# Will this change to a Trainium2 kernel pass its check?

The kernel runs 3 model parts in a row (switch, bloom560, glmedge) on the 8 cores of one Trainium2 chip. It is written with Tile and Bass and kept as a source tree under src/, which a build step joins into one file. The check builds it, runs it in the instruction-level simulator with the race detector on, and compares the outputs with a reference. The source before the change passes.

## The change

~~~diff
--- a/src/bloom560/sections.py
+++ b/src/bloom560/sections.py
@@ -86,7 +86,9 @@
         mlp.pick_rows(k, 0)
         gelu = mlp.up(k, 1)
         nc.scalar.preload_act_table_set(LN_EXP)
-        sums = glm_front.sum_rows(k, mlp.rows_down(k, mlp.pick_rows(k, 1, gelu)), lambda: mlp.down(k, 1, 0, range(4), gelu, start=True))
+        picked = mlp.pick_rows(k, 1, gelu)
+        mlp.down(k, 1, 0, range(2), gelu, start=True)
+        sums = glm_front.sum_rows(k, mlp.rows_down(k, picked), lambda: mlp.down(k, 1, 0, range(2, 4), gelu))
         finished(k, k.act, "ps", "hid2", "cols", "part2", "pq3")
         finished(k, k.dve, "pq3")
         up.multiply(range(2))
--- a/src/common/exchange.py
+++ b/src/common/exchange.py
@@ -14,6 +14,7 @@
 class Relay:
     def __init__(self, k, cc):
         self.k, self.cc, self.sems, self.leaving, self.moved = k, cc, list(cc.sems), [], []
+        self.sent, self.gone = self.take(2)
     def take(self, n):
         taken, self.sems = self.sems[:n], self.sems[n:]
         return taken
@@ -26,36 +27,40 @@
             for (out, in_), sem in zip(pairs, sems):
                 cc.wait_inc(sem, engines(back, in_).bit_count(), acquire=[out])
     def send(self, out, in_, **pattern):
-        local, sem = self.take(2)
-        self.cc.wait_inc(sem, self.cc.remote_dma_broadcast_einops(out, in_, remote_sem=sem, local_sem=local, **pattern), acquire=[out])
-        self.leaving.append((local, in_))
+        (sem,) = self.take(1)
+        self.cc.wait_inc(sem, self.cc.remote_dma_broadcast_einops(out, in_, remote_sem=sem, local_sem=self.sent, **pattern), acquire=[out])
+        self.leaving.append(in_)
     def settle(self):
-        for local, in_ in self.leaving:
-            self.cc.wait_inc(local, self.k.nc.gpsimd.remote_dma_broadcast_local_sem_inc, acquire_for_writing=[in_], block_collective=True)
+        if self.leaving:
+            inc = self.k.nc.gpsimd.remote_dma_broadcast_local_sem_inc * len(self.leaving)
+            self.cc.wait_inc(self.sent, inc, acquire_for_writing=self.leaving, block_collective=True)
         self.leaving = []
     def move(self, moves):
-        cc, sems, local = self.cc, self.take(len(moves)), self.take(len(moves))
+        n, cc = len(moves), self.cc
+        sems = self.take(min(n, 2))
         for arm in self.k.tc.SwitchCoreId([mybir.EngineType.Pool], n=128):
             rank = arm.logical % 8
             info = lambda of, r: get_cc_xor_peer_info(of, r, node_id_4=arm.node_id_4)
-            for i, (part, every, place) in enumerate(moves):
-                if rank:
-                    peer = info(arm.logical, rank)
-                    cc.remote_dma(place(rank), part, remote_sem=sems[i], local_sem=local[i], pid=peer.peer_pid, routing_id=peer.peer_routing_id, dma_engine_mask=engines(peer, part, i, len(moves)))
-                else:
-                    cc.wait_inc(sems[i], sum(engines(info(arm.logical ^ r, r), part, i, len(moves)).bit_count() for r in range(1, 8)), acquire=[every])
-        self.moved += [(sem, part, i, len(moves)) for i, ((part, _, _), sem) in enumerate(zip(moves, local))]
+            total = lambda i: sum(engines(info(arm.logical ^ r, r), moves[i][0], i, n).bit_count() for r in range(1, 8))
+            for i, (part, _, place) in enumerate(moves if rank else ()):
+                peer = info(arm.logical, rank)
+                cc.remote_dma(place(rank), part, remote_sem=sems[(i == n - 1) - 1], local_sem=self.gone, pid=peer.peer_pid, routing_id=peer.peer_routing_id, dma_engine_mask=engines(peer, part, i, n))
+            for sem, which in zip(sems, (range(n - 1), [n - 1])[-len(sems) :] if not rank else ()):
+                cc.wait_inc(sem, sum(map(total, which)), acquire=[moves[i][1] for i in which])
+        self.moved += [(part, i, n) for i, (part, _, _) in enumerate(moves)]
     def end(self):
         self.settle()
         for arm in self.k.tc.SwitchCoreId([mybir.EngineType.Pool], n=128) if self.moved else ():
             rank = arm.logical % 8
-            for sem, part, i, of in self.moved if rank else ():
-                mask = engines(get_cc_xor_peer_info(arm.logical, rank, node_id_4=arm.node_id_4), part, i, of)
-                self.cc.wait_inc(sem, mask.bit_count(), acquire_for_writing=[part])
+            if rank:
+                peer = get_cc_xor_peer_info(arm.logical, rank, node_id_4=arm.node_id_4)
+                left = sum(engines(peer, part, i, n).bit_count() for part, i, n in self.moved)
+                self.cc.wait_inc(self.gone, left, acquire_for_writing=[part for part, _, _ in self.moved])
 @contextmanager
-def relay(k, outs, moves, sends):
-    outs = outs + [every for _, every, _ in moves]
-    with k.tc.collective(replica_groups=CORES, shared_outs=outs, sems=len(outs) + sends + len(moves), stream="swap") as cc:
+def relay(k, outs, moves):
+    sems = len(outs) + sum(min(len(call), 2) for call in moves) + 2
+    outs = outs + [every for call in moves for _, every, _ in call]
+    with k.tc.collective(replica_groups=CORES, shared_outs=outs, sems=sems, stream="swap") as cc:
         to = Relay(k, cc)
         yield to
         to.end()
--- a/src/glmedge/config.py
+++ b/src/glmedge/config.py
@@ -1,5 +1,5 @@
 D, R, F = 2048, 1024, 768
 KT, FT = R // 128, F // 128
 EPS = 1e-6
-PIECES = (slice(0, 512), slice(512, 1024), slice(1024, 1536), slice(1536, 1792), slice(1792, 2048))
+PIECES = (slice(0, 512), slice(512, 1024), slice(1024, 1536), slice(1536, 2048))
 
--- a/src/glmedge/mlp.py
+++ b/src/glmedge/mlp.py
@@ -3,7 +3,7 @@
 from src.common.kernel import ACTF, ALU
 from src.common.order import finished
 from src.glmedge.config import FT, KT, PIECES
-BANKS = (2, 7, 3, 4, 5)
+BANKS = (2, 7, 3, 4)
 class Fold:
     def __init__(self, k, w):
         self.k, self.w, self.ticks = k, w, {}
--- a/src/glmedge/sections.py
+++ b/src/glmedge/sections.py
@@ -10,9 +10,9 @@
         act="ps gate3 x4 zeros",
         dve="ps gate3 hid3",
     ):
-        touch(k, act="y2_1 y2_3", dve="y2_0 y2_2 y2_4", spare=None)
+        touch(k, act="y2_1 y2_3", dve="y2_0 y2_2", spare=None)
         finished(k, k.act, "y2_1", "y2_3")
-        finished(k, k.dve, "y2_0", "y2_2", "y2_4")
+        finished(k, k.dve, "y2_0", "y2_2")
         k.nc.scalar.preload_act_table_set("silu_and_others")
         turned = mlp.turn(k)
         bloom_mlp.down(k, 0, 1, range(10, FT))
@@ -20,13 +20,13 @@
         finished(k, k.pe, "hid2", "pr_1", "wd2_2", "wd2_3")
         mlp.down(k, mlp.gate_up(k, turned))
 def finish(k):
-    with section(k, "glm_sum", pe="ps same16 parts3_0 parts3_1 parts3_2 parts3_3 parts3_4 pick3 y1b_0 y1b_1", act="ps zeros", dve="ps"):
+    with section(k, "glm_sum", pe="ps same16 parts3_0 parts3_1 parts3_2 parts3_3 pick3 y1b_0 y1b_1", act="ps zeros", dve="ps"):
         touch(k, spare=6)
         for n in range(2):
             mlp.residual(k, n)
             mlp.add_up(k, n)
-        for n in range(2, 5):
+        for n in range(2, 4):
             mlp.residual(k, n)
-        for n in range(2, 5):
+        for n in range(2, 4):
             mlp.add_up(k, n)
 
--- a/src/schedule.py
+++ b/src/schedule.py
@@ -26,7 +26,7 @@
         exchange(k, [(a.got2[:], a.mix2[:])], rearrange=HEADS)
         bloom.project(k)
         outs = [a.h3p[:], a.prq3[0:32, :], a.pr_0[:], a.x4n[:], a.pr_1[:]]
-        with relay(k, outs, y0.moves(), sends=1) as to:
+        with relay(k, outs, [y0.moves()]) as to:
             to.swap([(a.h3p[:], a.h3t[:])])
             to.move(y0.moves())
             bloom.neighbour(k)
@@ -39,7 +39,7 @@
         bloom.feed(k)
         on_rank0(k, y0.store)
         parts = [(getattr(a, f"parts3_{n}")[:], getattr(a, f"part3_{n}")[:]) for n in range(len(glm_mlp.PIECES))]
-        with relay(k, [out for out, _ in parts], y1.moves(0) + y1.moves(1) + y2.moves(), sends=len(parts)) as to:
+        with relay(k, [out for out, _ in parts], [y1.moves(0), y1.moves(1), y2.moves()]) as to:
             to.move(y1.moves(0))
             on_rank0(k, lambda: y1.store(0))
             glm.feed(k)
~~~

## Review

The diff alters the semaphores in src/common/exchange.py, the piece list of glmedge and the order of the down products in bloom560. What does the current Relay code in src/common/exchange.py look like, and who takes semaphores from it?

~~~text
$ cat -n src/common/exchange.py | sed -n '1,80p'
1	from contextlib import contextmanager
2	from concourse import mybir
3	from concourse.replica_groups import get_cc_xor_peer_info
4	from src.common.arena import BF
5	from src.common.kernel import CORES
6	def exchange(k, parts, **pattern):
7	    sent = k.nc.gpsimd.remote_dma_broadcast_local_sem_inc * len(parts)
8	    with k.tc.collective(replica_groups=CORES, shared_outs=[out for out, _ in parts], sems=len(parts) + 1) as cc:
9	        local, sems = cc.sems[0], cc.sems[1:]
10	        for (out, in_), sem in zip(parts, sems):
11	            inc = cc.remote_dma_broadcast_einops(out, in_, remote_sem=sem, local_sem=local, **pattern)
12	            cc.wait_inc(sem, inc, acquire=[out])
13	        cc.wait_inc(local, sent, acquire_for_writing=[in_ for _, in_ in parts], block_collective=True)
14	class Relay:
15	    def __init__(self, k, cc):
16	        self.k, self.cc, self.sems, self.leaving, self.moved = k, cc, list(cc.sems), [], []
17	    def take(self, n):
18	        taken, self.sems = self.sems[:n], self.sems[n:]
19	        return taken
20	    def swap(self, pairs):
21	        cc, sems = self.cc, self.take(len(pairs))
22	        for arm in self.k.tc.SwitchCoreId([mybir.EngineType.Pool], n=128):
23	            peer, back = (get_cc_xor_peer_info(x, 1, node_id_4=arm.node_id_4) for x in (arm.logical, arm.logical ^ 1))
24	            for (out, in_), sem in zip(pairs, sems):
25	                cc.remote_dma(out, in_, remote_sem=sem, pid=peer.peer_pid, routing_id=peer.peer_routing_id, dma_engine_mask=engines(peer, in_))
26	            for (out, in_), sem in zip(pairs, sems):
27	                cc.wait_inc(sem, engines(back, in_).bit_count(), acquire=[out])
28	    def send(self, out, in_, **pattern):
29	        local, sem = self.take(2)
30	        self.cc.wait_inc(sem, self.cc.remote_dma_broadcast_einops(out, in_, remote_sem=sem, local_sem=local, **pattern), acquire=[out])
31	        self.leaving.append((local, in_))
32	    def settle(self):
33	        for local, in_ in self.leaving:
34	            self.cc.wait_inc(local, self.k.nc.gpsimd.remote_dma_broadcast_local_sem_inc, acquire_for_writing=[in_], block_collective=True)
35	        self.leaving = []
36	    def move(self, moves):
37	        cc, sems, local = self.cc, self.take(len(moves)), self.take(len(moves))
38	        for arm in self.k.tc.SwitchCoreId([mybir.EngineType.Pool], n=128):
39	            rank = arm.logical % 8
40	            info = lambda of, r: get_cc_xor_peer_info(of, r, node_id_4=arm.node_id_4)
41	            for i, (part, every, place) in enumerate(moves):
42	                if rank:
43	                    peer = info(arm.logical, rank)
44	                    cc.remote_dma(place(rank), part, remote_sem=sems[i], local_sem=local[i], pid=peer.peer_pid, routing_id=peer.peer_routing_id, dma_engine_mask=engines(peer, part, i, len(moves)))
45	                else:
46	                    cc.wait_inc(sems[i], sum(engines(info(arm.logical ^ r, r), part, i, len(moves)).bit_count() for r in range(1, 8)), acquire=[every])
47	        self.moved += [(sem, part, i, len(moves)) for i, ((part, _, _), sem) in enumerate(zip(moves, local))]
48	    def end(self):
49	        self.settle()
50	        for arm in self.k.tc.SwitchCoreId([mybir.EngineType.Pool], n=128) if self.moved else ():
51	            rank = arm.logical % 8
52	            for sem, part, i, of in self.moved if rank else ():
53	                mask = engines(get_cc_xor_peer_info(arm.logical, rank, node_id_4=arm.node_id_4), part, i, of)
54	                self.cc.wait_inc(sem, mask.bit_count(), acquire_for_writing=[part])
55	@contextmanager
56	def relay(k, outs, moves, sends):
57	    outs = outs + [every for _, every, _ in moves]
58	    with k.tc.collective(replica_groups=CORES, shared_outs=outs, sems=len(outs) + sends + len(moves), stream="swap") as cc:
59	        to = Relay(k, cc)
60	        yield to
61	        to.end()
62	def on_rank0(k, work, *engines):
63	    for arm in k.tc.SwitchCoreId([mybir.EngineType.SP, *engines], n=128):
64	        if arm.logical % 8 == 0:
65	            work()
66	def engines(peer, part, i=0, of=1):
67	    bits = [1 << b for b in range(16) if peer.peer_dma_mask >> b & 1]
68	    n = max(1, min(part.shape[0] // 4, len(bits)))
69	    if n < len(bits):
70	        n = min(n, len(bits) // min(of, 4))
71	    first = n * i % len(bits)
72	    return sum(bits[first : first + n])
73	class Rows:
74	    def __init__(self, k, tiles, out):
75	        rows, at, self.k, self.parts = out[:, :].rearrange("(b r j) f -> b r j f", b=4, r=8), 0, k, []
76	        for tile in tiles:
77	            n = tile.shape[1]
78	            self.parts.append((tile, k.nc.dram_tensor(f"{tile.name}_all", [4, 8, 32, n], BF), rows[:, :, :, at : at + n]))
79	            at += n
80	    def own(self):
~~~

Relay hands one local semaphore to each send and each move before the change; after it sent and gone are shared within one relay. Lines 20 to 47 show the takers. In what order does src/schedule.py call swap, move, send and settle, and what lies between them?

~~~text
$ cat -n src/schedule.py | sed -n '1,80p'
1	from concourse import mybir
2	from src.bloom560 import sections as bloom
3	from src.common.exchange import Blocks, Rows, exchange, on_rank0, relay
4	from src.glmedge import mlp as glm_mlp
5	from src.glmedge import sections as glm
6	from src.switch import sections as switch
7	from src.switch.fallback import fallback, read_flag
8	HEADS, ROWS = "R p S t -> S p R t", "R (S j) a f -> S (R j) a f"
9	def run(k):
10	    a = k.a
11	    y0, y1 = Rows(k, [a.y0b], k.outs[0]), Rows(k, [a.y1b_0, a.y1b_1], k.outs[1])
12	    y2 = Blocks(k, glm_mlp.pieces(k), a.y2all, k.outs[2])
13	    with k.tc.manual_schedule():
14	        switch.attend(k)
15	        exchange(k, [(a.got1a[0:64], a.mix1a[0:64]), (a.got1b[64:128], a.mix1b[64:128])], rearrange=HEADS)
16	        switch.dispatch(k)
17	        exchange(k, [(a.sent_in[:], a.sent[:])], rearrange=ROWS, sizes=dict(j=16))
18	        switch.expert(k)
19	        exchange(k, [(a.back_in[:], a.back[:])], rearrange=ROWS, sizes=dict(j=16))
20	        fallback(k, read_flag(k))
21	        bloom.begin(k)
22	        quarters = enumerate((a.zall2_0, a.zall2_1, a.zall2_2, a.zall2_3))
23	        exchange(k, [(out[:].rearrange("p r k t -> p r (k t)"), a.z2t[:, b, :, :].rearrange("p k t -> p (k t)")) for b, out in quarters], repeat="R p f -> S p R f")
24	        bloom.attend(k)
25	        y0.own()
26	        exchange(k, [(a.got2[:], a.mix2[:])], rearrange=HEADS)
27	        bloom.project(k)
28	        outs = [a.h3p[:], a.prq3[0:32, :], a.pr_0[:], a.x4n[:], a.pr_1[:]]
29	        with relay(k, outs, y0.moves(), sends=1) as to:
30	            to.swap([(a.h3p[:], a.h3t[:])])
31	            to.move(y0.moves())
32	            bloom.neighbour(k)
33	            to.swap([(a.prq3[0:32, :], a.pq3[32:64, :])])
34	            to.swap([(a.pr_0[:], a.pp_0[:])])
35	            bloom.rows(k)
36	            to.send(a.x4n[:], a.z4[1:32:2, :], repeat="R j f -> S (R j) f")
37	            to.settle()
38	            to.swap([(a.pr_1[:], a.pp_1[:])])
39	        bloom.feed(k)
40	        on_rank0(k, y0.store)
41	        parts = [(getattr(a, f"parts3_{n}")[:], getattr(a, f"part3_{n}")[:]) for n in range(len(glm_mlp.PIECES))]
42	        with relay(k, [out for out, _ in parts], y1.moves(0) + y1.moves(1) + y2.moves(), sends=len(parts)) as to:
43	            to.move(y1.moves(0))
44	            on_rank0(k, lambda: y1.store(0))
45	            glm.feed(k)
46	            to.move(y1.moves(1))
47	            on_rank0(k, lambda: (y1.store(1), y1.own()))
48	            for part in parts:
49	                to.send(*part, rearrange="R (S j) f -> S (R j) f", sizes=dict(j=16))
50	            glm.finish(k)
51	            y2.own()
52	            to.move(y2.moves())
53	        on_rank0(k, y2.store, mybir.EngineType.Activation)
~~~

The schedule calls move with y0.moves(), y1.moves(0), y1.moves(1) and y2.moves(). In the new move a part with i equal to n-1 signals sems[0] and the others signal sems[-1], while for two semaphores the wait pairs sems[0] with range(n-1): a swapped pairing to weigh. How many moves does each call return?

~~~text
$ cat -n src/common/exchange.py | sed -n '73,150p'
73	class Rows:
74	    def __init__(self, k, tiles, out):
75	        rows, at, self.k, self.parts = out[:, :].rearrange("(b r j) f -> b r j f", b=4, r=8), 0, k, []
76	        for tile in tiles:
77	            n = tile.shape[1]
78	            self.parts.append((tile, k.nc.dram_tensor(f"{tile.name}_all", [4, 8, 32, n], BF), rows[:, :, :, at : at + n]))
79	            at += n
80	    def own(self):
81	        for tile, _, rows in self.parts:
82	            self.k.nc.sync.dma_start(out=rows[:, 0, :, :], in_=tile[:])
83	    def moves(self, i=0):
84	        tile, every, _ = self.parts[i]
85	        return [(tile[:], every[:, :, :, :], lambda rank: every[:, rank, :, :])]
86	    def store(self, i=0):
87	        _, every, rows = self.parts[i]
88	        pieces = lambda rows: rows.rearrange("r j f -> r (j f)").rearrange("r (c e) -> c r e", e=2048)
89	        sync = self.k.nc.sync
90	        if len(self.parts) > 1:
91	            out, in_ = (x.rearrange("b r j f -> (r j) b f") for x in (rows[:, 1:, :, :], every[:, 1:, :, :]))
92	            sync.dma_start(out=out, in_=in_)
93	            return
94	        for b in range(4):
95	            sync.dma_start(out=pieces(rows[b, 1:, :, :]), in_=pieces(every[b, 1:, :, :]))
96	class Blocks:
97	    def __init__(self, k, pieces, every, out):
98	        self.k, self.pieces, self.every, self.out = k, pieces, every, out
99	    def own(self):
100	        for piece, cols in self.pieces:
101	            self.k.nc.sync.dma_start(out=self.out[0:16, cols], in_=piece)
102	    def moves(self):
103	        place = lambda cols: lambda rank: self.every[16 * rank : 16 * rank + 16, cols]
104	        return [(piece, self.every[:, cols], place(cols)) for piece, cols in self.pieces]
105	    def store(self):
106	        last = self.pieces[-1][1]
107	        for cols in (slice(0, last.start), last):
108	            self.k.nc.scalar.dma_start(out=self.out[16:, cols], in_=self.every[16:, cols])
~~~

Blocks.moves returns one entry per piece, so y2.moves() has four with the new PIECES, and Rows.moves returns one. For four, parts 0 to 2 signal sems[1] and part 3 signals sems[0], while the waits are reversed. The Relay class waits through cc.wait_inc, at lines 27, 30, 34, 46 and 54 of src/common/exchange.py. Where does the library define wait_inc?

~~~text
$ grep -rnE 'def wait_inc|def remote_dma\b|def remote_dma_broadcast_local_sem_inc|remote_dma_broadcast_local_sem_inc *[:=]' lib/concourse
(library or docs, not printed)
~~~

src/schedule.py passes glm_mlp.pieces(k) and len(glm_mlp.PIECES). Where are PIECES, BANKS, parts3, part3 and y2 tiles bound to the piece list, over the whole of src/?

~~~text
$ grep -rnE 'PIECES|BANKS|parts3_|part3_|y2_|y2all|pieces\(' src
src/bloom560/mlp.py:6:BANKS = ((None, 2, 7, 3), (4, 5, 6, 3))
src/bloom560/mlp.py:10:    for g, number in enumerate(BANKS[side]):
src/schedule.py:12:    y2 = Blocks(k, glm_mlp.pieces(k), a.y2all, k.outs[2])
src/schedule.py:41:        parts = [(getattr(a, f"parts3_{n}")[:], getattr(a, f"part3_{n}")[:]) for n in range(len(glm_mlp.PIECES))]
src/common/exchange.py:95:            sync.dma_start(out=pieces(rows[b, 1:, :, :]), in_=pieces(every[b, 1:, :, :]))
src/glmedge/config.py:4:PIECES = (slice(0, 512), slice(512, 1024), slice(1024, 1536), slice(1536, 1792), slice(1792, 2048))
src/glmedge/sections.py:13:        touch(k, act="y2_1 y2_3", dve="y2_0 y2_2 y2_4", spare=None)
src/glmedge/sections.py:14:        finished(k, k.act, "y2_1", "y2_3")
src/glmedge/sections.py:15:        finished(k, k.dve, "y2_0", "y2_2", "y2_4")
src/glmedge/sections.py:23:    with section(k, "glm_sum", pe="ps same16 parts3_0 parts3_1 parts3_2 parts3_3 parts3_4 pick3 y1b_0 y1b_1", act="ps zeros", dve="ps"):
src/glmedge/mlp.py:5:from src.glmedge.config import FT, KT, PIECES
src/glmedge/mlp.py:6:BANKS = (2, 7, 3, 4, 5)
src/glmedge/mlp.py:55:    for n, cols in enumerate(PIECES):
src/glmedge/mlp.py:56:        out = a.bank(BANKS[n])[:, 0 : cols.stop - cols.start]
src/glmedge/mlp.py:62:        c(copy(getattr(a, f"part3_{n}")[:], out), by=2)
src/glmedge/mlp.py:63:        finished(k, c, f"part3_{n}", before=1)
src/glmedge/mlp.py:66:def pieces(k):
src/glmedge/mlp.py:67:    return [(getattr(k.a, f"y2_{n}")[rows(n), :], cols) for n, cols in enumerate(PIECES)]
src/glmedge/mlp.py:69:    return k.a.bank(n % 2)[rows(n), 0 : PIECES[n].stop - PIECES[n].start]
src/glmedge/mlp.py:71:    cols, y1b = slice(PIECES[n].start % 1024, (PIECES[n].stop - 1) % 1024 + 1), (k.a.y1b_0, k.a.y1b_1)
src/glmedge/mlp.py:75:    tick = k.pe(nc.tensor.matmul(total(k, n), a.same16[:], getattr(a, f"parts3_{n}")[:], start=False, stop=True))
src/glmedge/mlp.py:78:    c(copy(getattr(a, f"y2_{n}")[rows(n), :], total(k, n)), by=2)
src/glmedge/mlp.py:79:    finished(k, c, f"y2_{n}", before=1)
src/glmedge/plan.py:2:from src.glmedge.config import PIECES
src/glmedge/plan.py:6:    **stack(A0 + 22_016, *((f"part3_{n}", [p.stop - p.start], BF) for n, p in enumerate(PIECES))),
src/glmedge/plan.py:7:    **stack(WU2 + 16_384, *((f"parts3_{n}", [p.stop - p.start], BF) for n, p in enumerate(PIECES)), end=WU2 + 24_576),
src/glmedge/plan.py:11:    **stack(WU2 + 24_576, ("y2all", [2048], BF), *((f"y2_{n}", [p.stop - p.start], BF) for n, p in enumerate(PIECES))),
src/glmedge/load.py:1:def load_pieces(k, name, tile, pieces):
src/glmedge/load.py:7:    load_pieces(k, "gate", k.a.w3g, pieces)
src/glmedge/load.py:9:    load_pieces(k, "up", k.a.w3u, range(8))
~~~

Open hazards: reversed pairing, shared local counts, bank 5 dropped, and the reordered down products. How do lines 50 to 80 of src/glmedge/mlp.py use banks, rows and y2?

~~~text
$ cat -n src/glmedge/mlp.py | sed -n '1,80p'
1	from src.common.arena import BF
2	from src.common.columns import eight
3	from src.common.kernel import ACTF, ALU
4	from src.common.order import finished
5	from src.glmedge.config import FT, KT, PIECES
6	BANKS = (2, 7, 3, 4, 5)
7	class Fold:
8	    def __init__(self, k, w):
9	        self.k, self.w, self.ticks = k, w, {}
10	    def multiply(self, tiles=range(KT), on_dve=False):
11	        k, s, v, w = self.k, self.k.nc.scalar, self.k.nc.vector, self.w
12	        for t in tiles:
13	            x, g = w[:, 0, t, :], eight(k.a, "glmedge_g_m", t)
14	            self.ticks[t] = (k.dve, k.dve(v.tensor_scalar_mul(x, x, g))) if on_dve else (k.act, k.act(s.activation(x, x, ACTF.Copy, scale=g)))
15	    def add(self, tiles=range(KT), done=0):
16	        k, v, w = self.k, self.k.nc.vector, self.w
17	        for t in tiles:
18	            if t >= done:
19	                counter, tick = self.ticks[t]
20	                counter.wait(v, tick)
21	            last = v.scalar_tensor_tensor(w[:, 0, t, :], w[:, 1, t, :], eight(k.a, "glmedge_g_m", t, 1), w[:, 0, t, :], op0=ALU.mult, op1=ALU.add)
22	        k.dve(last)
23	def turn(k):
24	    nc, a, act = k.nc, k.a, k.act
25	    ticks = []
26	    for half, bank in enumerate((5, 6)):
27	        out = a.bank(bank, dtype=BF)[:, 0:512]
28	        for t in range(4):
29	            last = nc.tensor.transpose(out[:, 128 * t : 128 * t + 128], a.x4n[:, 4 * half + t :: KT], a.ident[:])
30	        k.pe.wait(nc.scalar, k.pe(last))
31	        ticks.append(act(nc.scalar.copy(a.x4[:, 4 * half : 4 * half + 4, :], out.rearrange("p (k r) -> p k r", k=4))))
32	    return ticks
33	def gate_up(k, turned):
34	    nc, a, pe, v, s, dve, act = k.nc, k.a, k.pe, k.nc.vector, k.nc.scalar, k.dve, k.act
35	    hid = a.hid3[:].rearrange("p m t -> p (m t)")
36	    ticks = []
37	    for i, w in enumerate((a.w3g, a.w3u)):
38	        for first, n in ((0, 4), (4, 2)):
39	            for m in range(first, first + n):
40	                out = a.bank(3 + 2 * i + first // 4)[:, 128 * (m % 4) : 128 * (m % 4) + 128]
41	                for t in range(KT):
42	                    act.wait(nc.tensor, turned[i or t // 4])
43	                    last = nc.tensor.matmul(out, w[:, 0, t, m::FT], a.x4[:, t, :], start=t == 0, stop=t == KT - 1)
44	            tick = pe(last)
45	            pe.wait(v if i else s, tick)
46	            lo, hi = 128 * first, 128 * (first + n)
47	            if i == 0:
48	                gate = act(s.activation(a.gate3[:, lo:hi], a.bank(3 + first // 4)[:, 0 : hi - lo], ACTF.Silu))
49	            else:
50	                act.wait(v, gate)
51	                ticks.append(dve(v.tensor_tensor(hid[:, lo:hi], a.gate3[:, lo:hi], a.bank(5 + first // 4)[:, 0 : hi - lo], op=ALU.mult)))
52	    return ticks
53	def down(k, hid):
54	    nc, a, pe = k.nc, k.a, k.pe
55	    for n, cols in enumerate(PIECES):
56	        out = a.bank(BANKS[n])[:, 0 : cols.stop - cols.start]
57	        for m in range(FT):
58	            k.dve.wait(nc.tensor, hid[m // 4])
59	            last = nc.tensor.matmul(out, a.hid3[:, m, :], a.wd3[:, m, cols], start=m == 0, stop=m == FT - 1)
60	        eng, c, copy = (nc.scalar, k.act, nc.scalar.copy) if n % 2 else (nc.vector, k.dve, nc.vector.tensor_copy)
61	        pe.wait(eng, pe(last))
62	        c(copy(getattr(a, f"part3_{n}")[:], out), by=2)
63	        finished(k, c, f"part3_{n}", before=1)
64	def rows(n):
65	    return slice(32 * (n // 2), 32 * (n // 2) + 16)
66	def pieces(k):
67	    return [(getattr(k.a, f"y2_{n}")[rows(n), :], cols) for n, cols in enumerate(PIECES)]
68	def total(k, n):
69	    return k.a.bank(n % 2)[rows(n), 0 : PIECES[n].stop - PIECES[n].start]
70	def residual(k, n):
71	    cols, y1b = slice(PIECES[n].start % 1024, (PIECES[n].stop - 1) % 1024 + 1), (k.a.y1b_0, k.a.y1b_1)
72	    k.nc.tensor.matmul(total(k, n), k.a.pick3[0:32, :], y1b[cols.start // 512][0:32, cols.start % 512 : (cols.stop - 1) % 512 + 1], start=True, stop=False)
73	def add_up(k, n):
74	    nc, a = k.nc, k.a
75	    tick = k.pe(nc.tensor.matmul(total(k, n), a.same16[:], getattr(a, f"parts3_{n}")[:], start=False, stop=True))
76	    eng, c, copy = (nc.scalar, k.act, nc.scalar.copy) if n % 2 else (nc.vector, k.dve, nc.vector.tensor_copy)
77	    k.pe.wait(eng, tick)
78	    c(copy(getattr(a, f"y2_{n}")[rows(n), :], total(k, n)), by=2)
79	    finished(k, c, f"y2_{n}", before=1)
~~~

Bank 4 at n equal to 3 follows n equal to 0 with m at 4, which waits for hid[1], so the gate read is over; residual takes columns 0 to 512 of y1b_1. BANKS at line 6 of src/bloom560/mlp.py gives the second side banks 4, 5, 6 and 3. How do down, rows_down, pick_rows and up use banks, and what does down do with its group range and start?

~~~text
$ cat -n src/bloom560/mlp.py | sed -n '1,80p'
1	from src.bloom560.config import FT, KT
2	from src.bloom560.outproj import HALVES
3	from src.common.columns import turned
4	from src.common.kernel import ACTF
5	from src.common.order import finished
6	BANKS = ((None, 2, 7, 3), (4, 5, 6, 3))
7	def up(k, side, ready=None):
8	    nc, a, pe, act, s = k.nc, k.a, k.pe, k.act, k.nc.scalar
9	    x, ticks = (a.h3t, a.h3p)[side], []
10	    for g, number in enumerate(BANKS[side]):
11	        first = number is None
12	        out = [a.bank(3 + m)[:, 0:128] if first else a.bank(number)[:, 128 * m : 128 * m + 128] for m in range(4)]
13	        if (side, g) == (0, 3):
14	            act.wait(nc.tensor, ticks[0])
15	        steps = [(m, t) for m in range(4) for t in range(KT)]
16	        for m, t in sorted(steps, key=lambda step: step[1]) if first else steps:
17	            if first:
18	                ready[t][0].wait(nc.tensor, ready[t][1])
19	            w = getattr(a, f"wu2_{t // 2}")
20	            last = nc.tensor.matmul(out[m], w[:, t % 2, 512 * g + m : 512 * g + 512 : 4], x[:, t, :], start=t == 0, stop=t == KT - 1)
21	        pe.wait(s, pe(last))
22	        for m in range(4):
23	            last = s.activation(a.hid2[:, FT * side + 4 * g + m, :], out[m], ACTF.Gelu_apprx_tanh, bias=turned(a, "bloom560_b_up", 4 * m + g))
24	        ticks.append(act(last))
25	    return ticks
26	def down(k, side, half, tiles, ticks=None, start=False, stop=False):
27	    nc, a, (lo, hi) = k.nc, k.a, HALVES[half]
28	    out = a.bank((2, 7)[half]) if side else a.ps[:, lo:hi]
29	    for m in tiles:
30	        if ticks:
31	            k.act.wait(nc.tensor, ticks[m // 4])
32	        w = getattr(a, f"wd2_{m // 4}")
33	        last = nc.tensor.matmul(out, a.hid2[:, FT * side + m, :], w[:, m % 4, lo:hi], start=start and m == 0, stop=stop and m == FT - 1, skip_group_check=not side)
34	    return k.pe(last)
35	def pick_rows(k, side, ticks=None):
36	    v, a, picked, cols = k.nc.vector, k.a, [], slice(16 * side, 16 * side + 16)
37	    for i, tick in enumerate(ticks or [0]):
38	        n = 4 if ticks else FT
39	        k.act.wait(v, tick)
40	        picked.append(k.dve(v.tensor_copy(a.hr2[:, n * i : n * i + n, cols], a.hid2[:, FT * side + n * i : FT * side + n * i + n, 1:32:2])))
41	    return picked
42	def rows_down(k, picked):
43	    nc, a, done = k.nc, k.a, []
44	    for half, (lo, hi) in enumerate(HALVES):
45	        for m in range(FT):
46	            k.dve.wait(nc.tensor, picked[m // 4])
47	            out, w = a.bank(4 + half)[32 * (m % 4) : 32 * (m % 4) + 32, :], getattr(a, f"wd2_{m // 4}")
48	            last = nc.tensor.matmul(out, a.hr2[:, m, :], w[:, m % 4, lo:hi], start=m < 4, stop=m >= FT - 4)
49	        done.append(k.pe(last))
50	    return done
51	def round_partial(k, half, tick):
52	    k.pe.wait(k.nc.vector, tick)
53	    k.dve(k.nc.vector.tensor_copy((k.a.pp_0, k.a.pp_1)[half][:], k.a.bank((2, 7)[half])), by=2)
54	    finished(k, k.dve, f"pp_{half}", before=1)
55	def round_own(k, half, tick):
56	    lo, hi = HALVES[half]
57	    k.pe.wait(k.nc.vector, tick)
58	    k.dve(k.nc.vector.tensor_copy((k.a.y1b_0, k.a.y1b_1)[half][:], k.a.ps[:, lo:hi]), by=2)
59	    finished(k, k.dve, f"y1b_{half}", before=1)
60	def add_partial(k, half):
61	    lo, hi = HALVES[half]
62	    return k.pe(k.nc.tensor.matmul(k.a.ps[:, lo:hi], k.a.ident[:], (k.a.pr_0, k.a.pr_1)[half][:], start=False, stop=True, skip_group_check=True))
~~~

The diff changes the hunk at lines 86 to 92 of src/bloom560/sections.py. What stands before and after the new down products in that section, and which tiles does finished release?

~~~text
$ cat -n src/bloom560/sections.py | sed -n '60,110p'
60	        warm(k, 2, 4)
61	        ticks = outproj.project(k)
62	        ready = outproj.norm(k, ticks)
63	        finished(k, k.act, "h3t")
64	        finished(k, k.dve, "h3t")
65	        for lo, _ in outproj.HALVES:
66	            biased = outproj.row_bias(k, 1, lo)
67	        kept = glm_front.keep_rows(k, k.pe(biased))
68	        gelu = mlp.up(k, 0, ready)
69	        k.act.wait(nc.sync, gelu[0])
70	        glm_load.load_up(k)
71	        glm_load.load_down(k)
72	        k.dve.wait(nc.tensor, kept)
73	        mlp.down(k, 0, 0, range(EARLY), gelu)
74	EARLY = 6
75	def neighbour(k):
76	    nc, v = k.nc, k.nc.vector
77	    with section(
78	        k, "bloom_neighbour",
79	        pe="ps h3p hid2 hr2 wu2_0 wu2_1 wu2_2 wu2_3 wd2_0 wd2_1 wd2_2 wd2_3",
80	        act="colv w3u",
81	        dve="ps colv w3g",
82	    ):
83	        gate, up = glm_mlp.Fold(k, k.a.w3g), glm_mlp.Fold(k, k.a.w3u)
84	        gate.multiply(on_dve=True)
85	        gate.add()
86	        mlp.pick_rows(k, 0)
87	        gelu = mlp.up(k, 1)
88	        nc.scalar.preload_act_table_set(LN_EXP)
89	        sums = glm_front.sum_rows(k, mlp.rows_down(k, mlp.pick_rows(k, 1, gelu)), lambda: mlp.down(k, 1, 0, range(4), gelu, start=True))
90	        finished(k, k.act, "ps", "hid2", "cols", "part2", "pq3")
91	        finished(k, k.dve, "pq3")
92	        up.multiply(range(2))
93	        glm_front.add_kept(k, sums)
94	        finished(k, k.dve, "part2", "x3r", "hid2", "hr2")
95	        mlp.round_partial(k, 0, mlp.down(k, 1, 0, range(4, FT), stop=True))
96	        mlp.down(k, 1, 1, range(3), start=True)
97	def rows(k):
98	    with section(
99	        k, "bloom_rows",
100	        pe="ps hid2 wd2_0 wd2_1 wd2_2 wd2_3",
101	        act="zeros colv w3u r3 gate3 y1r",
102	        dve="colv w3u x3r prq3 y1r r3",
103	    ):
104	        up = glm_mlp.Fold(k, k.a.w3u)
105	        glm_front.normalize(k)
106	        finished(k, k.dve, "z4")
107	        up.multiply(range(2, 8))
108	        mlp.round_partial(k, 1, mlp.down(k, 1, 1, range(3, FT), stop=True))
109	        finished(k, k.dve, "ps")
110	        up.add(range(2), done=2)
~~~

The open question is how many engines each of the four y2 moves uses for one peer. engines() in src/common/exchange.py takes the bits of peer_dma_mask, whose values no line has shown. Where in lib/concourse/replica_groups.py does get_cc_xor_peer_info choose the value?

~~~text
$ grep -rnE 'def get_cc_xor_peer_info|pcie_mask|d2d_mask|def dma_engine_|peer_dma_mask|first_half|0x[0-9a-f]+' lib/concourse/replica_groups.py
(library or docs, not printed)
~~~

lib/concourse/tile.py line 727 defines wait_inc. Which lines of that file treat the announced total of a slot, or what arrives beyond it, as an error?

~~~text
$ grep -rnE 'announced|more than (it|they|the) (wait|count)|never reach|too (few|many)|overshoot' lib/concourse/tile.py
(library or docs, not printed)
~~~

tile.py holds a check over announced slots. Does that check refuse a wrong total, or only a send that no wait announces?

~~~text
$ cat -n lib/concourse/tile.py | sed -n '1376,1440p'
(library or docs, not printed)
~~~

The function get_cc_xor_peer_info, which returns the peer's engine mask, starts at line 551 of lib/concourse/replica_groups.py. Is the mask the same for the four parts of one peer?

~~~text
$ cat -n lib/concourse/replica_groups.py | sed -n '530,590p'
(library or docs, not printed)
~~~

tile.py lines 1382 to 1401 compare sets of slots and hold no total; replica_groups.py line 563 gives one mask per peer pair. Does the reversed pairing in move stop rank 0 at the y2 arrivals?

## Verdict

1. The change merges local semaphores, gives each move call at most two arrival semaphores, cuts PIECES from five to four and splits a bloom down product.
2. Before, part i signalled sems[i] and rank 0 waited on sems[i].
3. Now (i == n - 1) - 1 is 0 for the last part and -1 for the others. With n = 4, part 3 signals sems[0] and parts 0 to 2 signal sems[1], but the waits pair sems[0] with range(3) and sems[1] with part 3.
4. engines() takes one mask per peer and 16 rows, so each part likely adds the same count c over seven peers. sems[0] gets c and waits for 3c, which does not arrive. Blocks.store reads columns 0 to 1536 first, on Act, and stays there.
5. The surplus on sems[1] could be a semaphore race (3c arrive, c awaited); its reader is the second Act DMA, behind the first. How the detector rates it was not read; open, weighed lower.
6. Moves with n = 1 use sems[0] on both sides.
7. Counts of slots fit: 8 taken of 5 + 1 + 2, and 10 of 4 + 4 + 2. sent is awaited once per relay, for one and four sends.
8. Bank 4 at n = 3 follows the hid[1] wait of n = 0; residual 3 reads y1b_1 columns 0 to 512.
9. down(range(2)) writes bank 2 after gelu[0], which follows the Act reads of side 0; rows_down uses banks 4 and 5.

Forecast: deadlock.

## The check

~~~text
tile_stack_switch_bloom560_glmedge.py: 40 modules, 1957 lines
E   concourse.bass_interp.DeadlockException: Deadlock detected!
Core 7 deadlocked waiting for Sem97 (barrier_Pool_Activation_PE_DVE_SP_release), sem=0 is_ge 1 in I-10307:  PE EventSemaphore wait:S[barrier_Pool_Activation_PE_DVE_SP_release]>=1  update:S[barrier_Pool_Activation_PE_DVE_SP_release]--1
Core 7 deadlocked waiting for Sem97 (barrier_Pool_Activation_PE_DVE_SP_release), sem=0 is_ge 1 in I-10309: DVE EventSemaphore wait:S[barrier_Pool_Activation_PE_DVE_SP_release]>=1  update:S[barrier_Pool_Activation_PE_DVE_SP_release]--1
Core 7 deadlocked waiting for Sem97 (barrier_Pool_Activation_PE_DVE_SP_release), sem=0 is_ge 1 in I-10305: ACT EventSemaphore wait:S[barrier_Pool_Activation_PE_DVE_SP_release]>=1  update:S[barrier_Pool_Activation_PE_DVE_SP_release]--1
Core 7 deadlocked waiting for Sem97 (barrier_Pool_Activation_PE_DVE_SP_release), sem=0 is_ge 1 in I-10311:  SP EventSemaphore wait:S[barrier_Pool_Activation_PE_DVE_SP_release]>=1  update:S[barrier_Pool_Activation_PE_DVE_SP_release]--1
(cores stuck: [0, 1, 2, 3, 4, 5, 6, 7]; every core's waits and its program are in check.log)
1 failed
~~~

## Finding the cause

The check reports a deadlock of the run with cores 0 to 7 stuck; the printed lines show core 7 at a release barrier, and do not show rank 0's wait. Which semaphore, value and target do the waits of core 0 in check.log name?

~~~text
$ grep -rnE 'Core 0 deadlocked' check.log
15834: I-8128: DVE br target=tile_context_88_test_tile_stack_switch_bloom560_glmedge_if_I-1694_true_loop_I-1708_body  layer= [WORKER 1] Core 0 deadlocked
15835: Core 0 deadlocked waiting for Sem96 (barrier_Pool_Activation_PE_DVE_SP_gather), sem=2 is_ge 4 in instruction I-10275
15836: Core 0 deadlocked waiting for Sem97 (barrier_Pool_Activation_PE_DVE_SP_release), sem=0 is_ge 1 in instruction I-10269
15837: Core 0 deadlocked waiting for Sem97 (barrier_Pool_Activation_PE_DVE_SP_release), sem=0 is_ge 1 in instruction I-10271
15838: Core 0 deadlocked waiting for Sem122 (collective_4_88), sem=68 is_ge 108 in instruction I-14636
15839: Core 0 deadlocked waiting for Sem139 (DMAHW4_88), sem=32 is_ge 48 in instruction I-14706
~~~

The other cores may wait for something else than the final barrier. What does Pool of each core wait for in check.log?

~~~text
$ grep -rnE 'deadlocked waiting.*(Pool EventSem|POOL|Pool +[A-Z])' check.log
(nothing)
~~~

Core 0 waits for collective_4_88 at 68 of 108 in I-14636, and for DMAHW4_88 at 32 of 48 in I-14706; the grep for Pool showed nothing. On which engine and for which buffer is each of these two instructions?

~~~text
$ grep -rnE 'I-(14636|14706)[: ]' check.log
25452: I-14636: ACT EventSemaphore wait:S[DMAHOSTGEN2_88]>=48 wait:S[collective_4_88]>=108  layer=timed_kernel
36948: I-14636: ACT EventSemaphore wait:S[DMAHOSTGEN2_88]>=48 wait:S[collective_4_88]>=108  layer=timed_kernel
66058: I-14636: ACT EventSemaphore wait:S[DMAHOSTGEN2_88]>=48 wait:S[collective_4_88]>=108  layer=timed_kernel
67298: I-14636: ACT EventSemaphore wait:S[DMAHOSTGEN2_88]>=48 wait:S[collective_4_88]>=108  layer=timed_kernel
71518: I-14636: ACT EventSemaphore wait:S[DMAHOSTGEN2_88]>=48 wait:S[collective_4_88]>=108  layer=timed_kernel
73787: I-14636: ACT EventSemaphore wait:S[DMAHOSTGEN2_88]>=48 wait:S[collective_4_88]>=108  layer=timed_kernel
74330: I-14636: ACT EventSemaphore wait:S[DMAHOSTGEN2_88]>=48 wait:S[collective_4_88]>=108  layer=timed_kernel
~~~

One is placed: I-14636 is an ACT wait for collective_4_88 at 108. No line of I-14706 was printed, so its engine stays open; the buffers were not shown. The shortfall on the first is 108 - 68 = 40. Does pairing the last part with the last semaphore on the sending side let the cores end?

Core 0 stands in I-14636, an ACT wait for collective_4_88 at 108, with 68 there; cores 1 to 7 are among the stuck. That wait is likely the one before the first DMA of Blocks.store on Act, columns 0 to 1536 of y2all. In Relay.move the change sends with sems[(i == n - 1) - 1]: for n = 4 parts 0 to 2 signal sems[1] and part 3 signals sems[0]. The wait beside it pairs sems[0] with range(n - 1), three parts, and sems[1] with the last. The missing 108 - 68 = 40 is likely two parts of 20 increments each, which went to the other semaphore. The index expression in the cc.remote_dma line set it off; moves with n = 1 have one semaphore and are untouched.

~~~diff
--- a/src/common/exchange.py
+++ b/src/common/exchange.py
@@ -44,7 +44,7 @@
             total = lambda i: sum(engines(info(arm.logical ^ r, r), moves[i][0], i, n).bit_count() for r in range(1, 8))
             for i, (part, _, place) in enumerate(moves if rank else ()):
                 peer = info(arm.logical, rank)
-                cc.remote_dma(place(rank), part, remote_sem=sems[(i == n - 1) - 1], local_sem=self.gone, pid=peer.peer_pid, routing_id=peer.peer_routing_id, dma_engine_mask=engines(peer, part, i, n))
+                cc.remote_dma(place(rank), part, remote_sem=sems[-(i == n - 1)], local_sem=self.gone, pid=peer.peer_pid, routing_id=peer.peer_routing_id, dma_engine_mask=engines(peer, part, i, n))
             for sem, which in zip(sems, (range(n - 1), [n - 1])[-len(sems) :] if not rank else ()):
                 cc.wait_inc(sem, sum(map(total, which)), acquire=[moves[i][1] for i in which])
         self.moved += [(part, i, n) for i, (part, _, _) in enumerate(moves)]
~~~

The check likely passes. With n = 4 the index is 0 for parts 0 to 2 and -1 for part 3, as the waits expect, and with n = 1 it is the single semaphore. The remaining risk is a report on the shared local semaphore gone, whose sends complete in any order before one summed wait.

~~~text
tile_stack_switch_bloom560_glmedge.py: 40 modules, 1957 lines
Relative error of output 0 in the simulator: 4.141e-03
Relative error of output 1 in the simulator: 6.897e-03
Relative error of output 2 in the simulator: 7.866e-03
1 passed
~~~

## Why

In Relay.move (src/common/exchange.py) the change sent with sems[(i == n - 1) - 1]. For the four y2 moves, parts 0 to 2 signalled sems[1] and part 3 signalled sems[0], while rank 0's waits paired sems[0] with parts 0 to 2 and sems[1] with part 3. The run deadlocked: core 0 stood in I-14636, an ACT wait for collective_4_88 at 108, with 68 there. That this wait precedes the first DMA of Blocks.store, and that the missing 40 are two parts of 20, is likely but was not printed. Changing the index alone, to sems[-(i == n - 1)], made the check pass.

In the source before the change and in the version that passed, each moved part signalled the semaphore whose wait counted it; in the version that deadlocked, the y2 parts did not.

Read before the verdict: src/common/exchange.py:1-80, src/schedule.py:1-80, src/common/exchange.py:73-150, src/glmedge/mlp.py:1-80, src/bloom560/mlp.py:1-80, src/bloom560/sections.py:60-110, lib/concourse/tile.py:1376-1440, lib/concourse/replica_groups.py:530-590.
